# Will this change to a Trainium2 kernel pass its check?

The kernel runs 3 model parts in a row (loftr, citri, dsdec) on the 8 cores of one Trainium2 chip. It is written with Tile and Bass and kept as a source tree under src/, which a build step joins into one file. The check builds it, runs it in the instruction-level simulator with the race detector on, and compares the outputs with a reference. The source before the change passes.

## The change

~~~diff
--- a/src/dsdec/absorb.py
+++ b/src/dsdec/absorb.py
@@ -33,9 +33,11 @@
             s.act(a.copy(msg[:, :, h, 0:LATC, :], out))
         else:
             s.dve(v.tensor_copy(msg[:, :, h, 0:LATC, :], out))
-    ps = k.bank16(ROTATED)[0:ROT, 0:128]
+    ps = k.bank16(ROTATED)[:, 0:128]
     wait(nc.tensor, turned)
-    wait(v, s.pe(nc.tensor.transpose(ps, k["qr"][:, :, :].rearrange("p h e -> p (h e)"), k["ident"][:, :])))
+    for copy in range(2):
+        m = nc.tensor.transpose(ps[ROT * copy:ROT * copy + ROT], k["qr"][:, :, :].rearrange("p h e -> p (h e)"), k["ident"][:, :])
+    wait(v, s.pe(m))
     ps = ps.rearrange("p (h t) -> p h t", h=OWN_HEADS)[:, :, 0:TOKENS].rearrange("p h (s j) -> p h s j", j=SEQS)
-    s.dve(v.tensor_copy(msg[0:ROT, :, :, LATC, :].rearrange("p s h j -> p h s j"), ps))
+    s.dve(v.tensor_copy(msg[:, :, :, LATC, :].rearrange("p s h j -> p h s j"), ps))
 
--- a/src/dsdec/cache.py
+++ b/src/dsdec/cache.py
@@ -1,19 +1,19 @@
 from src.common import warm
 from src.common.sync import wait
-from src.dsdec.config import LATC, OWN_HEADS, PASTC, ROT, SEQS
+from src.dsdec.config import LATC, OWN_HEADS, PASTC, SEQS
 BANK, SPIN = {"dve": 6, "act": 7}, 4
-PIECES = [(b, c) for b in range(SEQS) for c in range(0, LATC, 2)] + [(b, LATC) for b in range(0, SEQS, 2)]
+PIECES = [(b, c) for b in range(SEQS) for c in range(0, LATC, 2)] + [(0, LATC), (2, LATC)]
 def piece(k, s, i, engine, last=(), bank=None):
     nc, (b, c) = k.nc, PIECES[i]
-    rows = ROT if c == LATC else 128
-    ps = k.bank16(bank or BANK[engine])[0:rows, :].rearrange("p (x s e) -> p x s e", x=2, s=PASTC)
+    count = min(2, SEQS // 2 - b) if c == LATC else 2
+    ps = k.bank16(bank or BANK[engine]).rearrange("p (x s e) -> p x s e", x=2, s=PASTC)[:, 0:count]
     wait(nc.tensor, *last)
-    for x in range(2):
+    for x in range(count):
         for n in range(PASTC):
             source = k["rot"][:, b + x, n, :] if c == LATC else k[f"lat{b}"][:, n, 128 * (c + x):128 * (c + x) + 128]
             m = nc.tensor.transpose(ps[:, x, n, :], source, k["ident"][:, :])
     m = s.pe(m)
-    out = k["rotT"][:, b:b + 2, :] if c == LATC else k["latT"][:, b, c:c + 2, :]
+    out = k["rotT"][:, b:b + count, :] if c == LATC else k["latT"][:, b, c:c + 2, :]
     ps = ps.rearrange("p x s e -> p x (s e)")
     if engine == "act":
         wait(nc.scalar, m)
--- a/src/dsdec/load.py
+++ b/src/dsdec/load.py
@@ -1,11 +1,12 @@
-from src.dsdec.config import PIECES, SEQS
+from src.dsdec.config import PIECES, ROT, SEQS
 def halves(k, slot, name):
     source = k.ins[name][:, :].rearrange("(h c p) n -> h p c n", h=2, p=128)
     return [(f"{slot}{i}", k[f"{slot}{i}"][:, :, :], source[i]) for i in range(2)]
 def cache(k):
     lat = k.ins["dsdec_lat_past"][:, :, :].rearrange("b (p s) c -> b p s c", p=128)
-    rot = k.ins["dsdec_rot_past"][:, :, :].rearrange("b (p s) c -> p b s c", p=128)
-    return [(f"lat{b}", k[f"lat{b}"][:, :, :], lat[b]) for b in range(SEQS)] + [("rot", k["rot"][:, :, :, :], rot)]
+    rot = k.ins["dsdec_rot_past"][:, :, :].rearrange("(i t) (p s) c -> t i p s c", t=2, p=128)
+    pairs = [("rot", k["rot"][:, i, :, ROT * t:ROT * t + ROT], rot[t, i]) for i in range(SEQS // 2) for t in range(2)]
+    return [(f"lat{b}", k[f"lat{b}"][:, :, :], lat[b]) for b in range(SEQS)] + pairs
 def by_heads(k, slot):
     return [(slot, k[slot][:, :, :, :], k.ins["dsdec_" + slot][:, :, :].rearrange("(c p) h e -> p c h e", p=128))]
 def whole(k, slot, name):
--- a/src/dsdec/plan.py
+++ b/src/dsdec/plan.py
@@ -9,9 +9,9 @@
                                                       ("w_gate", HID, "diag", 0, "up", "ffn_up"),
                                                       ("w_upd", HID, "wa", 14592, "conv", "ffn_up")) for i in range(2)]
     return lat + pairs + [
-        Slot("rot", (128, SEQS, PASTC, 64), BF16, "latn", 24576, "load", "cache"),
+        Slot("rot", (128, SEQS // 2, PASTC, 128), BF16, "latn", 24576, "load", "cache"),
         Slot("latT", (128, SEQS, LATC, 512), BF16, "latt", 0, "cache", "scores"),
-        Slot("rotT", (64, SEQS, 512), BF16, "latt", 24576, "cache", "scores"),
+        Slot("rotT", (128, SEQS // 2, 512), BF16, "latt", 24576, "cache", "scores"),
         Slot("w_kv", (128, CHUNKS, KV), BF16, "wa", 12288, "conv", "project"),
         Slot("w_uk", (128, LATC, OWN_HEADS, 128), BF16, "wa", 30720, "conv", "uk"),
         Slot("ukT", (128, OWN_HEADS, 512), BF16, "wa", 30720, "uk_out", "absorb"),
--- a/src/dsdec/run.py
+++ b/src/dsdec/run.py
@@ -3,7 +3,7 @@
 from src.common.names import ACT
 from src.common.sync import Section
 from src.dsdec import absorb, cache, context, ffn, fresh, merge, project, scores
-BESIDE_GATE, BESIDE_QUERIES = range(8, 11), range(11, 15)
+BESIDE_GATE, BESIDE_QUERIES = range(8, 11), range(11, 14)
 LATS = " ".join(f"lat{b}" for b in range(6))
 def turn_cache(k, name, numbers, spins, engines=("act", "dve")):
     with Section(k, name, **cache.touched(numbers, engines)) as s:
@@ -64,16 +64,16 @@
         merge.values(k, s)
 def out(k):
     with Section(k, "dsdec_out", pe="ones land_m w_od b2 b7", dve="xs x2s x2s16 b2") as s:
-        warm.spin(k, 11)
+        warm.spin(k, 13)
         s.early(merge.project(k, s), "x2s16")
 def ffn_up(k):
     with Section(k, "dsdec_up", pe="ones ident land_x h2Td w_gate0 w_gate1 w_upd0 w_upd1 fold small hidd b2 b3 b4 b5 b6 b7",
                  act="land_x junk small gated b5", pool="small half",
                  dve="vecs2 h2Td small gated hidd hidTd b2 b3 b4 b5 b6") as s:
-        warm.spin(k, 11)
+        warm.spin(k, 14)
         ffn.up(k, s)
 def ffn_down(k):
     with Section(k, "dsdec_down", pe="ones land_h w_downd b1 b7", dve="ys x2s b1") as s:
-        warm.spin(k, 11)
+        warm.spin(k, 13)
         ffn.down(k, s)
 
--- a/src/dsdec/scores.py
+++ b/src/dsdec/scores.py
@@ -3,13 +3,14 @@
 from src.common.sync import wait
 from src.dsdec.config import LATC, OWN_HEADS, PARTS, ROT, ROWS, SCALE, SEQS
 PAST, NEW = 2, 3
-def part(k, name, c):
-    return k[name][0:ROT, c] if c == LATC else k[name][:, c]
 def operands(k, s):
     land = landed(k).rearrange("p x c (i t) -> p t c i x", t=2)
     q32 = k["q32"][:, :, :, :].rearrange("p c (i t) x -> p t c i x", t=2)
-    even = s.dve(k.nc.vector.tensor_copy(q32[:, 0, :, :, 0:16], land[:, 0]))
-    return even, s.act(k.nc.scalar.copy(q32[:, 1, :, :, 16:32], land[:, 1]))
+    even, odd = slice(0, ROT), slice(ROT, 2 * ROT)
+    s.dve(k.nc.vector.tensor_copy(q32[:, 0, 0:LATC, :, 0:16], land[:, 0, 0:LATC]))
+    s.act(k.nc.scalar.copy(q32[:, 1, 0:LATC, :, 16:32], land[:, 1, 0:LATC]))
+    return (s.dve(k.nc.vector.tensor_copy(q32[even, 0, LATC, :, 0:16], land[even, 0, LATC])),
+            s.act(k.nc.scalar.copy(q32[odd, 1, LATC, :, 16:32], land[odd, 1, LATC])))
 def dense(k, s):
     return s.act(k.nc.scalar.copy(k["qd"][:, :, :].rearrange("p c (j x) -> p c j x", x=16), landed(k).rearrange("p x c j -> p c j x")))
 def landed(k):
@@ -20,14 +21,14 @@
     for c in range(PARTS):
         for g in range(SEQS // 2):
             j = 2 * g + t
-            cache = k["rotT"][:, j, :] if c == LATC else k["latT"][:, j, c, :]
-            m = nc.tensor.matmul(out[32 * g:32 * g + 32, :], part(k, "q32", c)[:, j, :], cache, start=t + c == 0,
+            cache = k["rotT"][:, g, :] if c == LATC else k["latT"][:, j, c, :]
+            m = nc.tensor.matmul(out[32 * g:32 * g + 32, :], k["q32"][:, c, j, :], cache, start=t + c == 0,
                                  stop=t == 1 and c == PARTS - 1, skip_group_check=True)
     return s.pe(m)
 def new(k, s, *ready):
     nc, new = k.nc, k.bank(NEW)[0:ROWS, 0:SEQS]
     wait(nc.tensor, *ready)
-    terms = [(part(k, "qd", c), k["rotnT"][:, :] if c == LATC else k["newT"][:, c, :]) for c in range(PARTS)]
+    terms = [(k["qd"][:, c], k["newT"][:, c, :]) for c in range(LATC)] + [(k["qd"][0:ROT, LATC], k["rotnT"][:, :])]
     return s.pe(chain(k, new, terms))
 def softmax(k, s, past, new):
     v, a, small = k.nc.vector, k.nc.scalar, k["small"]
--- a/src/schedule.py
+++ b/src/schedule.py
@@ -66,7 +66,7 @@
     k.stream.run("stream_query", citri_load.scale(k) + dsdec_load.early(k))
     citri.hidden(k)
     gather(k, 1, k["land_hsum"][:, :], k["msg_hsum"][:, :], "R p f -> S (R p) f")
-    dsdec.fill(k, "hT1", "sqT", "msg_q", "q32", "p32")
+    dsdec.fill(k, "hT1", "sqT", "q32", "p32")
     rows_from_first(k, 3, k["y48"][:, :, :].rearrange("p c t -> p (c t)"), k["y48s"][:, :, :].rearrange("p c t -> p (c t)"), last=True)
     k.stream.pause("y48")
     k.stream.run("stream_gate", dsdec_load.middle(k))
~~~

## Review

The change pairs two sequences in rot's 128 columns, packs rotT onto 128 partitions, drops msg_q from a fill, and cuts BESIDE_QUERIES to range(11, 14). What sections does run.py build, in what engine order, and which piece numbers does each take?

~~~text
$ cat -n src/dsdec/run.py | sed -n '1,80p'
1	from src.citri import finish, pool
2	from src.common import warm
3	from src.common.names import ACT
4	from src.common.sync import Section
5	from src.dsdec import absorb, cache, context, ffn, fresh, merge, project, scores
6	BESIDE_GATE, BESIDE_QUERIES = range(8, 11), range(11, 15)
7	LATS = " ".join(f"lat{b}" for b in range(6))
8	def turn_cache(k, name, numbers, spins, engines=("act", "dve")):
9	    with Section(k, name, **cache.touched(numbers, engines)) as s:
10	        cache.pieces(k, s, numbers, engines)
11	        warm.spin(k, spins, bank=cache.SPIN)
12	def turn_uk(k):
13	    with Section(k, "dsdec_uk", pe="w_uk ident b6 b7", act="ukT b7", dve="ukT b6") as s:
14	        cache.keys_up(k, s)
15	def fill(k, *names):
16	    with Section(k, "fill_" + names[0], pool=" ".join(names)) as s:
17	        absorb.fill(k, s, *names)
18	def query(k):
19	    with Section(k, "dsdec_query",
20	                 pe="ones land_hsum parts w_sq mean16 squeezed w_ex sqT ident hT1 w_qd0 w_qd1 w_kv qn ukT qnT qr lat4 lat5 "
21	                    "b0 b1 b2 b3 b4 b5 b6 b7",
22	                 act="vecs2 squeezed gate xdT sqT qnT msg_q latT b1 b2 b5 b6",
23	                 dve="parts mean vecs2 mean16 gate gls y48 x48 xdT hT1 small qn kvs turns qc qs qr msg_q b0 b1 b3 b4 b7",
24	                 pool="small half") as s:
25	        last, gate = pool.run(k, s)
26	        s.early(last, "w_down0 w_down1 w_down2 w_down3")
27	        m = ()
28	        for i in BESIDE_GATE:
29	            m = cache.piece(k, s, i, "act", m, bank=2)
30	            warm.spin(k, 1, bank=5)
31	        absorb.run(k, s, *project.run(k, s, finish.kept(k, s, gate)))
32	def wait_for_queries(k):
33	    lists = cache.touched(BESIDE_QUERIES)
34	    with Section(k, "dsdec_wait", pe=lists["pe"] + " pick bias2 squeezed w_ex xsel b0 b1 b3",
35	                 act=lists["act"] + " primed half b0 b3", dve=lists["dve"] + " xdT xsel xs yb ls yls sig y0p b1") as s:
36	        gate = pool.rows(k, s)
37	        s.early(gate, "sig")
38	        warm.prime(k, s, ACT.Exp)
39	        merge.residual(k, s)
40	        s.early(finish.own(k, s, gate), "y1")
41	        warm.spin(k, 5, bank=cache.SPIN)
42	        cache.pieces(k, s, BESIDE_QUERIES, spins=2)
43	def score(k):
44	    with Section(k, "dsdec_score", pe="ones q32 qd latT rotT new newT rotn rotnT ident b0 b1 b2 b3",
45	                 act="land_q land_k junk q32 qd p small b2", pool="small half",
46	                 dve="land_q land_k q32 small turns kc ks rotn g_c new newT rotnT dots owner spread b1 b2 b3") as s:
47	        ready = scores.operands(k, s)
48	        new = fresh.normed(k, s)
49	        dense = scores.dense(k, s)
50	        warm.spin(k, 2, bank=0)
51	        scores.past(k, s, 0, ready[0])
52	        turned = fresh.turned(k, s, *new)
53	        past = scores.past(k, s, 1, ready[1])
54	        scores.softmax(k, s, past, scores.new(k, s, dense, turned))
55	        warm.spin(k, 5, bank=0)
56	def attend(k):
57	    with Section(k, "dsdec_context", pe=f"p spread spreadT p32 new ctx ident {LATS} b0 b4 b5 b6",
58	                 act="spreadT primed half b5", dve="p32 ctx small msg_c b0 b4 b6") as s:
59	        context.run(k, s)
60	        warm.prime(k, s, ACT.Silu)
61	def values(k):
62	    with Section(k, "dsdec_values", pe="ones land_c w_uv b1 b7", dve="mixTd b1") as s:
63	        warm.spin(k, 11)
64	        merge.values(k, s)
65	def out(k):
66	    with Section(k, "dsdec_out", pe="ones land_m w_od b2 b7", dve="xs x2s x2s16 b2") as s:
67	        warm.spin(k, 11)
68	        s.early(merge.project(k, s), "x2s16")
69	def ffn_up(k):
70	    with Section(k, "dsdec_up", pe="ones ident land_x h2Td w_gate0 w_gate1 w_upd0 w_upd1 fold small hidd b2 b3 b4 b5 b6 b7",
71	                 act="land_x junk small gated b5", pool="small half",
72	                 dve="vecs2 h2Td small gated hidd hidTd b2 b3 b4 b5 b6") as s:
73	        warm.spin(k, 11)
74	        ffn.up(k, s)
75	def ffn_down(k):
76	    with Section(k, "dsdec_down", pe="ones land_h w_downd b1 b7", dve="ys x2s b1") as s:
77	        warm.spin(k, 11)
78	        ffn.down(k, s)
~~~

The diff keeps rot at latn 24576 and rotT at latt 24576 in plan.py. Which slots share those regions and the regions of msg_q, q32 and land_q, and until which section does each live?

~~~text
$ cat -n src/dsdec/plan.py | sed -n '1,80p'
1	from src.common.arena import Slot
2	from src.common.names import BF16, F32
3	from src.dsdec.config import (CHUNKS, HID, KV, LATC, OWN_HEADS, PAD, PART, PARTS, PASTC, QUERY, ROWS, SEQS, SLICE, TOKENS)
4	def weights():
5	    half = CHUNKS // 2
6	    lat = [Slot(f"lat{b}", (128, PASTC, 512), BF16, "latn", 4096 * b, "load", "context") for b in range(SEQS)]
7	    pairs = [Slot(f"{n}{i}", (128, half, cols), BF16, region, at + 2 * half * cols * i, first, last)
8	             for n, cols, region, at, first, last in (("w_qd", OWN_HEADS * QUERY, "wa", 0, "up", "project"),
9	                                                      ("w_gate", HID, "diag", 0, "up", "ffn_up"),
10	                                                      ("w_upd", HID, "wa", 14592, "conv", "ffn_up")) for i in range(2)]
11	    return lat + pairs + [
12	        Slot("rot", (128, SEQS, PASTC, 64), BF16, "latn", 24576, "load", "cache"),
13	        Slot("latT", (128, SEQS, LATC, 512), BF16, "latt", 0, "cache", "scores"),
14	        Slot("rotT", (64, SEQS, 512), BF16, "latt", 24576, "cache", "scores"),
15	        Slot("w_kv", (128, CHUNKS, KV), BF16, "wa", 12288, "conv", "project"),
16	        Slot("w_uk", (128, LATC, OWN_HEADS, 128), BF16, "wa", 30720, "conv", "uk"),
17	        Slot("ukT", (128, OWN_HEADS, 512), BF16, "wa", 30720, "uk_out", "absorb"),
18	        Slot("w_od", (128, CHUNKS, SLICE), BF16, "cup", 11264, "down", "merge"),
19	        Slot("w_uv", (128, LATC, OWN_HEADS, 128), BF16, "wa", 25856, "conv", "mix_d"),
20	        Slot("w_downd", (128, 8, 3, SLICE), BF16, "cdown", 0, "kept", "ffn_down"),
21	        Slot("turns", (128, 2, 32), BF16, "const", 5280, "load", "end"),
22	        Slot("g_c", (SEQS, 512), BF16, "const", 5408, "load", "end"),
23	    ]
24	def slots():
25	    w, c, d = "work", "cup", "cdown"
26	    message = OWN_HEADS * PARTS * SEQS, OWN_HEADS * LATC * SEQS
27	    return weights() + [
28	        Slot("xdT", (128, CHUNKS // 2, TOKENS), BF16, w, 0, "kept", "own_gate"),
29	        Slot("sqT", (128, CHUNKS // 2, PAD), BF16, w, 1024, "kept", "project"),
30	        Slot("xsel", (128, 2, TOKENS), BF16, w, 768, "own_gate", "own_gate"),
31	        Slot("hT1", (128, CHUNKS, PAD), BF16, w, 2048, "kept", "project"),
32	        Slot("kvs", (TOKENS, KV), F32, w, 4096, "absorb", "absorb"),
33	        Slot("land_k", (SEQS, 8, KV), F32, c, 28672, "kept", "fresh"),
34	        Slot("qn", (128, 128), BF16, w, 4384, "absorb", "absorb"),
35	        Slot("qc", (128, 2, 32), F32, w, 4640, "absorb", "absorb"),
36	        Slot("qs", (128, 2, 32), F32, w, 4896, "absorb", "absorb"),
37	        Slot("qr", (128, 2, 32), BF16, w, 5152, "absorb", "absorb"),
38	        Slot("qnT", (128, 2, PAD), BF16, w, 7616, "absorb", "absorb"),
39	        Slot("msg_q", (128, 8, message[0]), BF16, w, 5504, "kept", "absorb"),
40	        Slot("land_q", (128, 8, message[0]), BF16, w, 6496, "kept", "scores"),
41	        Slot("q32", (128, PARTS, SEQS, 32), BF16, w, 25600, "kept", "scores"),
42	        Slot("p32", (128, PASTC, SEQS, 32), BF16, w, 27520, "kept", "context"),
43	        Slot("land_x", (128, 8, PART), BF16, c, 21504, "kept", "ffn_up"),
44	        Slot("land_h", (128, 8, 3 * PAD), BF16, c, 23552, "kept", "ffn_down"),
45	        Slot("land_y", (128, 8, PART), BF16, c, 26624, "kept", "end"),
46	        Slot("land_m", (128, 8, OWN_HEADS * PAD), BF16, c, 1024, "kept", "merge"),
47	        Slot("x2s", (128, PART), F32, d, 14336, "merge", "ffn_down"),
48	        Slot("x2s16", (128, PART), BF16, d, 14848, "merge", "merge"),
49	        Slot("xs", (128, PART), BF16, d, 15104, "own_gate", "merge"),
50	        Slot("h2Td", (128, CHUNKS, PAD), BF16, d, 15360, "ffn_up", "ffn_up"),
51	        Slot("gated", (128, HID), F32, d, 17408, "ffn_up", "ffn_up"),
52	        Slot("hidd", (PAD, HID), BF16, d, 18816, "ffn_up", "ffn_up"),
53	        Slot("hidTd", (128, 3, PAD), BF16, d, 19520, "kept", "ffn_up"),
54	        Slot("ys", (128, PART), BF16, d, 19904, "ffn_down", "end"),
55	        Slot("new", (SEQS, 512), BF16, d, 20160, "fresh", "context"),
56	        Slot("newT", (128, LATC, SEQS), BF16, d, 21184, "fresh", "scores"),
57	        Slot("rotn", (SEQS, 2, 32), BF16, d, 21248, "fresh", "fresh"),
58	        Slot("rotnT", (64, SEQS), BF16, d, 21376, "fresh", "scores"),
59	        Slot("kc", (SEQS, 2, 32), F32, d, 21408, "fresh", "fresh"),
60	        Slot("ks", (SEQS, 2, 32), F32, d, 21664, "fresh", "fresh"),
61	        Slot("junk", (128, 1024), BF16, d, 21920, "fresh", "ffn_up"),
62	        Slot("dots", (ROWS, SEQS), F32, d, 23968, "scores", "scores"),
63	        Slot("spread", (ROWS, SEQS), BF16, d, 24000, "scores", "context"),
64	        Slot("spreadT", (SEQS, ROWS), BF16, d, 24032, "context", "context"),
65	        Slot("p", (ROWS, 512), BF16, d, 24224, "scores", "context"),
66	        Slot("ctx", (ROWS, 512), BF16, d, 25248, "context", "context"),
67	        Slot("msg_c", (128, 8, message[1]), BF16, d, 26272, "context", "context"),
68	        Slot("land_c", (128, 8, message[1]), BF16, c, 0, "kept", "mix_d"),
69	        Slot("mixTd", (128, OWN_HEADS, PAD), BF16, d, 27808, "kept", "mix_d"),
70	        Slot("qd", (128, PARTS, ROWS), BF16, d, 28064, "scores", "scores"),
71	    ]
~~~

The diff drops msg_q from the fill in schedule.py. In what order do the fill, the streams and the sections stand in schedule.py?

~~~text
$ cat -n src/schedule.py | sed -n '1,80p'
1	from src.citri import load as citri_load
2	from src.citri import plan as citri_plan
3	from src.citri import run as citri
4	from src.citri import taps
5	from src.common import consts, vectors
6	from src.common.exchange import gather, open_links, rows_from_first, rows_to_first, scatter
7	from src.common.names import BF16
8	from src.common.stream import Stream
9	from src.dsdec import load as dsdec_load
10	from src.dsdec import plan as dsdec_plan
11	from src.dsdec import run as dsdec
12	from src.loftr import load as loftr_load
13	from src.loftr import plan as loftr_plan
14	from src.loftr import run as loftr
15	ORDER = ["load", "norm_in", "keys", "cache", "query", "taps", "state", "mix", "attn_out", "mlp", "handover", "conv", "uk", "uk_out",
16	         "up", "down", "pool", "kept", "project", "absorb", "own_gate", "fresh", "scores", "context", "citri_out", "y1_out", "mix_d", "merge",
17	         "ffn_up", "ffn_down", "end"]
18	def slots():
19	    return consts.slots() + vectors.slots() + loftr_plan.slots() + citri_plan.slots() + dsdec_plan.slots()
20	def loads(k):
21	    nc, table = k.nc, consts.tables(k.nc)
22	    consts.load_cast(k, table)
23	    k.rank = nc.partition_id()
24	    own, side = loftr_load.rows(k)
25	    k.stream.group("rows_own", nc.sync, own)
26	    k.stream.group("rows_side", nc.sync, side)
27	    k.stream.group("vectors_early", nc.scalar, vectors.rows(k, "vec_rows", vectors.EARLY))
28	    k.stream.group("taps", nc.scalar, vectors.taps(k))
29	    k.stream.group("bias_early", nc.scalar, vectors.bias_rows(k, range(4)))
30	    k.stream.run("stream_loftr", loftr_load.weights(k, "w_k", "w_v", "w_q", "w_o") + dsdec_load.cache(k)[0:3])
31	    k.stream.group("vectors_late", nc.sync, vectors.rows(k, "vec_rows2", vectors.LATE) + vectors.bias_rows(k, range(4, 8)))
32	    k.stream.group("tables", nc.sync, consts.rest(k, table) + dsdec_load.constants(k))
33	    loftr_load.fills(k)
34	def store(k, out, landing):
35	    k.nc.sync.dma_start(out=out, in_=landing, cond=k.rank < 1)
36	def run(k):
37	    with k.tc.manual_schedule():
38	        k.stream = Stream(k)
39	        k.rows0, k.tail0, k.rows1 = (k.nc.dram_tensor(name, [8, rows, cols], BF16)[:, :, :] for name, rows, cols in (
40	            ("y0_rows", 128, 512), ("y0_tail", 32, 512), ("y1_rows", 128, 1024)))
41	        landings = [k[n][:] for n in ("land_state", "land_hsum", "x48", "y48")] + [k.rows0, k.tail0]
42	        with open_links(k, landings, 5) as k.links:
43	            first_layers(k)
44	        landings = [k[n][:] for n in ("land_q", "land_k", "land_c", "land_m", "land_x", "land_h", "land_y")]
45	        with open_links(k, landings + [k.rows1], 8) as k.links:
46	            last_layer(k)
47	def first_layers(k):
48	    loads(k)
49	    loftr.front(k)
50	    taps.by_pool(k, 2)
51	    gather(k, 0, k["land_state"][:, :, :], k["part"][:, :])
52	    taps.by_pool(k, 3)
53	    k.stream.pause("land_state")
54	    up, down = loftr_load.weights(k, "w_mup", "w_mdown")
55	    lat = dsdec_load.cache(k)
56	    k.stream.run("stream_loftr2", [lat[3], up, down])
57	    k.stream.run("stream_citri", citri_load.weights(k) + lat[4:])
58	    loftr.queries(k)
59	    taps.by_pool(k, 1)
60	    dsdec.turn_cache(k, "cache_a", range(0, 6), 3)
61	    loftr.middle(k)
62	    rows_from_first(k, 2, k["x48"][:, :, :].rearrange("p c t -> p (c t)"), k["x48s"][:, :, :].rearrange("p c t -> p (c t)"))
63	    rows_to_first(k, 4, [(lambda r: k.rows0[r], k["y0a"][:, :]), (lambda r: k.tail0[r], k["y0b"][0:32, :])], [k.rows0, k.tail0])
64	    for odd in range(2):
65	        k.nc.scalar.dma_start(out=k["y0p"][64 * odd:64 * odd + 64, :], in_=k["y0a"][odd::2, :])
66	    k.stream.run("stream_query", citri_load.scale(k) + dsdec_load.early(k))
67	    citri.hidden(k)
68	    gather(k, 1, k["land_hsum"][:, :], k["msg_hsum"][:, :], "R p f -> S (R p) f")
69	    dsdec.fill(k, "hT1", "sqT", "msg_q", "q32", "p32")
70	    rows_from_first(k, 3, k["y48"][:, :, :].rearrange("p c t -> p (c t)"), k["y48s"][:, :, :].rearrange("p c t -> p (c t)"), last=True)
71	    k.stream.pause("y48")
72	    k.stream.run("stream_gate", dsdec_load.middle(k))
73	def last_layer(k):
74	    dsdec.turn_uk(k)
75	    dsdec.query(k)
76	    dsdec.fill(k, "xs", "mixTd", "hidTd")
77	    scatter(k, 0, k["land_q"][:, :, :], k["msg_q"][:, :, :])
78	    scatter(k, 1, k["land_k"][:, :, :], k["kvs"][:, :], "R (S j) f -> S j R f")
79	    dsdec.wait_for_queries(k)
80	    k.stream.pause("land_q")
~~~

The schedule lines show the fill of msg_q and q32 on Pool at line 69, then query at 75, then the scatter of msg_q at 77. Open hazards: six rot DMAs under one name, msg_q's first writer moving, unwritten rows of msg_q or q32, piece numbering, transposes into partition 64. What does absorb.py's fill write, and does absorb.run write every element of msg_q without it?

~~~text
$ cat -n src/dsdec/absorb.py | sed -n '1,60p'
1	from src.common.sync import wait
2	from src.common.names import ALU
3	from src.dsdec.config import KV, LATC, NOPE, OWN_HEADS, PAD, PARTS, QUERY, ROT, SEQS, TOKENS
4	from src.dsdec.project import FRESH, OUT
5	from src.dsdec.rotate import rotate
6	TURNED, LATENT, ROTATED = 5, (6, 3), 4
7	def fill(k, s, *names):
8	    for name in names:
9	        s.pool(k.nc.gpsimd.memset(k[name][:, :, TOKENS:PAD] if name in ("hT1", "sqT") else k[name][:], 0.0))
10	def run(k, s, query, root, fresh):
11	    nc, v, a, factor = k.nc, k.nc.vector, k.nc.scalar, k["small"][:, 3:4]
12	    q = k.bank(OUT)[:, 0:QUERY]
13	    wait(v, query, root)
14	    m = s.dve(v.tensor_scalar(k["qn"][:, :], q[:, 0:NOPE], factor, None, ALU.mult))
15	    ps = k.bank16(TURNED)[:, 0:128]
16	    wait(nc.tensor, m)
17	    m = s.pe(nc.tensor.transpose(ps, k["qn"][:, :], k["ident"][:, :]))
18	    wait(a, m)
19	    m = s.act(a.copy(k["qnT"][:, :, :].rearrange("p h t -> p (h t)"), ps))
20	    wait(v, fresh)
21	    s.dve(v.tensor_scalar(k["kvs"][:, :], k.bank(FRESH)[0:TOKENS, 0:KV], k["small"][0:TOKENS, 3:4], None, ALU.mult))
22	    turned = rotate(k, s, q[:, NOPE:].rearrange("p (h e) -> p h e", e=32), 128, factor, k["qc"], k["qs"], k["qr"])
23	    wait(nc.tensor, m)
24	    msg = k["msg_q"][:, :, :].rearrange("p s (h c j) -> p s h c j", h=OWN_HEADS, c=PARTS)
25	    for h, bank in enumerate(LATENT):
26	        out = k.bank(bank)[:, 0:LATC * TOKENS].rearrange("p (c t) -> p c t", c=LATC)
27	        for c in range(LATC):
28	            m = nc.tensor.matmul(out[:, c, :], k["ukT"][:, h, 128 * c:128 * c + 128], k["qnT"][:, h, 0:TOKENS], start=True,
29	                                 stop=True)
30	        wait(a if h == 0 else v, s.pe(m))
31	        out = out.rearrange("p c (s j) -> p s c j", j=SEQS)
32	        if h == 0:
33	            s.act(a.copy(msg[:, :, h, 0:LATC, :], out))
34	        else:
35	            s.dve(v.tensor_copy(msg[:, :, h, 0:LATC, :], out))
36	    ps = k.bank16(ROTATED)[0:ROT, 0:128]
37	    wait(nc.tensor, turned)
38	    wait(v, s.pe(nc.tensor.transpose(ps, k["qr"][:, :, :].rearrange("p h e -> p (h e)"), k["ident"][:, :])))
39	    ps = ps.rearrange("p (h t) -> p h t", h=OWN_HEADS)[:, :, 0:TOKENS].rearrange("p h (s j) -> p h s j", j=SEQS)
40	    s.dve(v.tensor_copy(msg[0:ROT, :, :, LATC, :].rearrange("p s h j -> p h s j"), ps))
~~~

The schedule showed cache(k)[0:3], lat[3] and lat[4:] being streamed, so rot rides in lat[4:]. How does the Stream class mark tiles that have several DMAs under one name?

~~~text
$ cat -n src/common/stream.py | sed -n '1,80p'
1	RING = 4
2	class Stream:
3	    def __init__(self, k):
4	        self.k, self.next = k, 0
5	        self.ring = [k.tc.alloc_semaphore(f"stream_{i}") for i in range(RING)]
6	    def run(self, name, loads):
7	        k, engine = self.k, self.k.nc.sync
8	        done, count = {}, {}
9	        with k.tc.tile_critical(name=name, done=done):
10	            for slot, out, source in loads:
11	                sem = self.ring[self.next % RING]
12	                self.next += 1
13	                if sem.name in count:
14	                    engine.wait_ge(sem, count[sem.name])
15	                engine.dma_start(out=out, in_=source).then_inc(sem, 16)
16	                count[sem.name] = count.get(sem.name, 0) + 16
17	                done.setdefault((sem, count[sem.name]), []).append(k[slot][:])
18	    def pause(self, landing):
19	        sync = self.k.nc.sync
20	        sync.keepalive_nop([sync.lower_ap(self.k[landing][:])])
21	    def group(self, name, engine, loads):
22	        k, done = self.k, {}
23	        sem = k.tc.alloc_semaphore(name)
24	        with k.tc.tile_critical(name=name, done=done):
25	            for _, out, source in loads:
26	                engine.dma_start(out=out, in_=source).then_inc(sem, 16)
27	            done[sem, 16 * len(loads)] = [k[slot][:] for slot in dict.fromkeys(load[0] for load in loads)]
~~~

The run.py lines showed that each Section lists tiles by engine, msg_q under act and dve in dsdec_query. How does Section acquire and release a tile, and what do s.act, s.dve and wait count?

~~~text
$ cat -n src/common/sync.py | sed -n '1,80p'
1	ENGINES = ("pe", "act", "dve", "pool")
2	def lines(tc):
3	    return {e: tc.alloc_semaphore(f"line_{e}") for e in ENGINES}
4	class Section:
5	    def __init__(self, k, name, **uses):
6	        self.k, self.uses, self.done = k, uses, {}
7	        self.count = dict.fromkeys(ENGINES, 0)
8	        self.guard = k.tc.tile_critical(name=name, done=self.done)
9	    def __enter__(self):
10	        self.guard.__enter__()
11	        return self
12	    def __exit__(self, *error):
13	        if error[0] is None:
14	            for e, names in self.uses.items():
15	                assert self.count[e], f"{e} has no mark"
16	                self.early((self.k.lines[e], self.count[e]), names)
17	            assert all(e in self.uses for e in ENGINES if self.count[e]), "an engine's tensors are not listed"
18	        return self.guard.__exit__(*error)
19	    def early(self, mark, names):
20	        mark = (self.k.lines.get(mark[0], mark[0]), mark[1]) if isinstance(mark[0], str) else mark
21	        self.done.setdefault(mark, []).extend(self.k[n][:] for n in names.split())
22	    def _mark(self, engine, inst):
23	        self.count[engine] += 1
24	        inst.then_inc(self.k.lines[engine], 1)
25	        return self.k.lines[engine], self.count[engine]
26	    def pe(self, inst):
27	        return self._mark("pe", inst)
28	    def act(self, inst):
29	        return self._mark("act", inst)
30	    def dve(self, inst):
31	        return self._mark("dve", inst)
32	    def pool(self, inst):
33	        return self._mark("pool", inst)
34	def wait(engine, *marks):
35	    for sem, count in marks:
36	        engine.wait_ge(sem, count)
~~~

Stream.run lists rot's mark once per DMA over four ring semaphores, and Section counts marks from zero per section. With the change, absorb's last DVE copy writes chunk 4 of msg_q on all 128 partitions. The scores.py lines in the diff showed operands, past and new over q32, rotT and qd. How do past and new contract the rotary chunk, and how do the landing's dimensions split by parity?

~~~text
$ cat -n src/dsdec/scores.py | sed -n '1,70p'
1	from src.common.matmul import chain
2	from src.common.names import ACT, ALU, AX
3	from src.common.sync import wait
4	from src.dsdec.config import LATC, OWN_HEADS, PARTS, ROT, ROWS, SCALE, SEQS
5	PAST, NEW = 2, 3
6	def part(k, name, c):
7	    return k[name][0:ROT, c] if c == LATC else k[name][:, c]
8	def operands(k, s):
9	    land = landed(k).rearrange("p x c (i t) -> p t c i x", t=2)
10	    q32 = k["q32"][:, :, :, :].rearrange("p c (i t) x -> p t c i x", t=2)
11	    even = s.dve(k.nc.vector.tensor_copy(q32[:, 0, :, :, 0:16], land[:, 0]))
12	    return even, s.act(k.nc.scalar.copy(q32[:, 1, :, :, 16:32], land[:, 1]))
13	def dense(k, s):
14	    return s.act(k.nc.scalar.copy(k["qd"][:, :, :].rearrange("p c (j x) -> p c j x", x=16), landed(k).rearrange("p x c j -> p c j x")))
15	def landed(k):
16	    return k["land_q"][:, :, :].rearrange("p r (h c j) -> p (r h) c j", h=OWN_HEADS, c=PARTS)
17	def past(k, s, t, ready):
18	    nc, out = k.nc, k.bank(PAST)[0:ROWS, :]
19	    wait(nc.tensor, ready)
20	    for c in range(PARTS):
21	        for g in range(SEQS // 2):
22	            j = 2 * g + t
23	            cache = k["rotT"][:, j, :] if c == LATC else k["latT"][:, j, c, :]
24	            m = nc.tensor.matmul(out[32 * g:32 * g + 32, :], part(k, "q32", c)[:, j, :], cache, start=t + c == 0,
25	                                 stop=t == 1 and c == PARTS - 1, skip_group_check=True)
26	    return s.pe(m)
27	def new(k, s, *ready):
28	    nc, new = k.nc, k.bank(NEW)[0:ROWS, 0:SEQS]
29	    wait(nc.tensor, *ready)
30	    terms = [(part(k, "qd", c), k["rotnT"][:, :] if c == LATC else k["newT"][:, c, :]) for c in range(PARTS)]
31	    return s.pe(chain(k, new, terms))
32	def softmax(k, s, past, new):
33	    v, a, small = k.nc.vector, k.nc.scalar, k["small"]
34	    out = k.bank(PAST)[0:ROWS, :]
35	    wait(v, past)
36	    top = s.dve(v.tensor_reduce(small[0:ROWS, 10:11], out, AX.X, ALU.max))
37	    wait(v, new)
38	    m = s.dve(v.tensor_tensor(k["dots"][:, :], k.bank(NEW)[0:ROWS, 0:SEQS], k["owner"][:, :], ALU.mult))
39	    wait(v, m)
40	    m = s.dve(v.tensor_reduce(small[0:ROWS, 9:10], k["dots"][:, :], AX.X, ALU.add))
41	    wait(v, top, m)
42	    m = s.dve(v.tensor_scalar(small[0:ROWS, 11:12], small[0:ROWS, 10:11], small[0:ROWS, 9:10], -SCALE, ALU.max, ALU.mult))
43	    wait(a, m)
44	    s.act(a.activation(k["p"][:, :], out, ACT.Exp, bias=small[0:ROWS, 11:12], scale=SCALE, accum_out=small[0:ROWS, 12:13]))
45	    m = s.act(a.activation(small[0:ROWS, 13:14], small[0:ROWS, 9:10], ACT.Exp, bias=small[0:ROWS, 11:12], scale=SCALE))
46	    wait(v, m)
47	    s.dve(v.tensor_scalar(k["spread"][:, :], k["owner"][:, :], small[0:ROWS, 13:14], None, ALU.mult))
48	    m = s.dve(v.tensor_tensor(small[0:ROWS, 14:15], small[0:ROWS, 12:13], small[0:ROWS, 13:14], ALU.add))
49	    wait(v, m)
50	    s.dve(v.reciprocal(small[0:ROWS, 15:16], small[0:ROWS, 14:15]))
~~~

The diff transposes qr into partitions 64 to 127, which absorb.py does not do today. What do the docs say of tile_critical and of the output partitions a transpose may use?

~~~text
$ grep -rnE 'tile_critical|done=|tile_position|base partition|start partition' docs
(library or docs, not printed)
~~~

The grep named 02-tile.md lines 118 to 160 for tile_critical with done. How does a section with done wait at entry, per engine and per tile, and what happens to a tile listed under several semaphores?

~~~text
$ cat -n docs/trainium-docs/programming-models/02-tile.md | sed -n '114,172p'
(library or docs, not printed)
~~~

Line 147 of 02-tile.md counts a tile listed at more than one semaphore value in done= as done once every one of those values has been reached. The absorb lines show msg_q's first write moving from Pool's fill to Act and DVE in dsdec_query, and the plan.py lines showed msg_q in work at 5504 from kept to absorb. Which of citri/plan.py's slots in work cover bytes 5504 to 6463?

~~~text
$ cat -n src/citri/plan.py | sed -n '1,60p'
1	from src.citri.config import CHUNKS, HALF, HIDDEN, KEPT, TAPS
2	from src.common.arena import Slot
3	from src.common.names import BF16, F32
4	def slots():
5	    w, c = "work", "const"
6	    halves = (128, HALF // 2, 138)
7	    out = [Slot(f"w_up{i}", (128, CHUNKS, 512), BF16, "cup", 8192 * i, "load", "up") for i in range(4)]
8	    out += [Slot(f"w_down{i}", (128, 4, 1024), BF16, "cdown", 8192 * i, "load", "pool") for i in range(4)]
9	    return out + [
10	        Slot("xT_lo", halves, BF16, w, 15712, "handover", "conv"),
11	        Slot("xT_hi", halves, BF16, w, 16288, "handover", "conv"),
12	        Slot("diag_a", (128, 2, TAPS, 256), BF16, "wa", 0, "taps", "conv"),
13	        Slot("diag_b", (128, 2, TAPS, 256), BF16, "diag", 0, "taps", "conv"),
14	        Slot("un", (128, CHUNKS, 128), BF16, w, 0, "conv", "conv"),
15	        Slot("cstats", (128, 12), F32, w, 23040, "conv", "conv"),
16	        Slot("cstat", (128, 3), F32, w, 23104, "conv", "conv"),
17	        Slot("hTc", (128, CHUNKS, 128), BF16, w, 2048, "conv", "up"),
18	        Slot("hidc", (128, HIDDEN, 128), BF16, w, 4096, "up", "down"),
19	        Slot("hsum", (128, HIDDEN), BF16, c, 2752, "up", "up"),
20	        Slot("hsum32", (128, HIDDEN), F32, c, 4192, "up", "up"),
21	        Slot("msg_hsum", (HIDDEN, 128), BF16, w, 24768, "up", "up"),
22	        Slot("land_hsum", (128, 128), BF16, c, 6432, "load", "pool"),
23	        Slot("parts", (128, 8, HIDDEN), BF16, w, 25024, "pool", "pool"),
24	        Slot("mean", (128, CHUNKS), F32, c, 2784, "pool", "pool"),
25	        Slot("yb", (128, 1024), BF16, w, 8192, "down", "citri_out"),
26	        Slot("y1", (128, 1024), BF16, w, 10240, "citri_out", "y1_out"),
27	        Slot("squeezed", (128, 128), BF16, w, 12288, "pool", "own_gate"),
28	        Slot("mean16", (128, CHUNKS), BF16, w, 12544, "pool", "pool"),
29	        Slot("y0p", (128, 512), BF16, w, 12576, "conv", "citri_out"),
30	        Slot("ls", (128, 1024), BF16, w, 16896, "down", "citri_out"),
31	        Slot("sig", (128, 1024), BF16, w, 18944, "own_gate", "citri_out"),
32	        Slot("yls", (128, 1024), BF16, w, 20992, "own_gate", "citri_out"),
33	        Slot("y48s", (128, CHUNKS, KEPT), BF16, w, 23552, "down", "down"),
34	        Slot("x48s", (128, HALF, KEPT), BF16, w, 24320, "handover", "conv"),
35	        Slot("x48", (128, HALF, KEPT), BF16, w, 29696, "load", "kept"),
36	        Slot("y48", (128, CHUNKS, KEPT), BF16, w, 30720, "load", "kept"),
37	        Slot("gate", (128, CHUNKS), F32, w, 24704, "pool", "kept"),
38	        Slot("gls", (128, CHUNKS), F32, w, 24736, "pool", "kept"),
39	        Slot("w_sq", (128, CHUNKS, 128), BF16, "gate", 0, "load", "pool"),
40	        Slot("w_ex", (128, 1024), BF16, "gate", 2048, "load", "own_gate"),
41	    ]
~~~

The plan puts hidc in work from 4096 on, live from up to down. For sections with done=, the 02-tile.md lines say that Tile orders, at the edges of a body, accesses to tensors that alloc_sbuf_tensor_at placed on shared bytes under different names, and that inside a body the kernel orders its own instructions. The doc grep gave 01-tensor-engine.md lines 431 and 432: the output's start partition picks the column tile. Which banks do the query projections use, and is bank 4, ROTATED, free on partitions 64 to 127?

~~~text
$ cat -n src/dsdec/project.py | sed -n '1,60p'
1	from src.common import norms
2	from src.common.matmul import chain
3	from src.common.names import ACT, ALU
4	from src.common.sync import wait
5	from src.common.vectors import of
6	from src.dsdec.config import CHUNKS, EPS, KV, PAD, QUERY, TOKENS
7	OUT, FOLD, FRESH = 7, 0, 1
8	ORDER = [c + d for c in (0, 4) for d in (0, 1, 2, 3, 8, 9, 10, 11)]
9	def factor(k, s, halves):
10	    for half, ready in enumerate(halves):
11	        wait(k.nc.scalar, ready)
12	        part = slice(4 * half, 4 * half + 4)
13	        m = s.act(k.nc.scalar.activation(k["sqT"][:, part, 0:TOKENS], k["xdT"][:, part, :], ACT.Square))
14	    return m
15	def root(k, s, ready):
16	    nc, small, out = k.nc, k["small"], k.bank(FOLD)[:, 0:1]
17	    wait(nc.tensor, ready)
18	    for copy in range(2):
19	        m = chain(k, out[PAD * copy:PAD * copy + PAD, :], [(k["sqT"][:, c, :], k["ones"][:, 0:1]) for c in range(8)], shared=True)
20	    wait(nc.vector, s.pe(m))
21	    m = s.dve(nc.vector.tensor_scalar(small[:, 2:3], out, 1.0 / 1024, EPS, ALU.mult, ALU.add))
22	    return norms.root(k, s, small[:, 3:4], small[:, 2:3], k["half"][:, :], m)
23	def run(k, s, halves):
24	    nc, v, turned = k.nc, k.nc.vector, []
25	    squares = factor(k, s, halves)
26	    for half, ready in enumerate(halves):
27	        wait(v, ready)
28	        for copy in (0, 8):
29	            c = copy + 4 * half
30	            gain = of(k, "dsdec_g_a", c, 4).unsqueeze(2).to_broadcast([128, 4, TOKENS])
31	            m = s.dve(v.tensor_tensor(k["hT1"][:, c:c + 4, 0:TOKENS], k["xdT"][:, 4 * half:4 * half + 4, :], gain, ALU.mult))
32	        turned.append(m)
33	    out = k.bank(OUT)
34	    for n, c in enumerate(ORDER):
35	        if n % 8 == 0:
36	            wait(nc.tensor, turned[n // 8])
37	        if n == 12:
38	            norm = root(k, s, squares)
39	        for h in range(2):
40	            w = k[f"w_qd{c // 8}"][:, c % 8, QUERY * h:QUERY * h + QUERY]
41	            m = nc.tensor.matmul(out[PAD * h:PAD * h + PAD, 0:QUERY], k["hT1"][:, c, :], w, start=n == 0, stop=n == CHUNKS - 1,
42	                                 skip_group_check=True)
43	    query = s.pe(m)
44	    return query, norm, s.pe(chain(k, k.bank(FRESH)[0:PAD, 0:KV], [(k["hT1"][:, c, :], k["w_kv"][:, c, :]) for c in range(CHUNKS)]))
~~~

project.py line 41 already writes matmuls at an output partition of PAD times h. Bank 4 in dsdec_query is the open point, with ROTATED 4 written on partitions 64 to 127 by the change. Which lines of src/dsdec take a bank, and does another user of bank 4 lie in that section?

~~~text
$ grep -rnE 'bank(16)?\(|^[A-Z_, ]+ = .*[0-9]|bank=' src/dsdec
src/dsdec/fresh.py:6:TURN = 1
src/dsdec/fresh.py:18:    nc, v, ps = k.nc, k.nc.vector, k.bank16(TURN)
src/dsdec/absorb.py:6:TURNED, LATENT, ROTATED = 5, (6, 3), 4
src/dsdec/absorb.py:12:    q = k.bank(OUT)[:, 0:QUERY]
src/dsdec/absorb.py:15:    ps = k.bank16(TURNED)[:, 0:128]
src/dsdec/absorb.py:21:    s.dve(v.tensor_scalar(k["kvs"][:, :], k.bank(FRESH)[0:TOKENS, 0:KV], k["small"][0:TOKENS, 3:4], None, ALU.mult))
src/dsdec/absorb.py:26:        out = k.bank(bank)[:, 0:LATC * TOKENS].rearrange("p (c t) -> p c t", c=LATC)
src/dsdec/absorb.py:36:    ps = k.bank16(ROTATED)[0:ROT, 0:128]
src/dsdec/config.py:1:SEQS, TOKENS, HEADS, OWN_HEADS = 6, 48, 16, 2
src/dsdec/config.py:2:PAD = 64
src/dsdec/config.py:3:WIDTH, CHUNKS = 2048, 16
src/dsdec/config.py:4:NOPE, ROT = 128, 64
src/dsdec/config.py:6:LAT, LATC = 512, 4
src/dsdec/config.py:7:PAST, PASTC = 512, 4
src/dsdec/config.py:8:KV = (512 + ROT) // 8
src/dsdec/config.py:9:PARTS = LATC + 1
src/dsdec/config.py:11:SLICE, PART = WIDTH // 8, 128
src/dsdec/config.py:12:HID = 352
src/dsdec/config.py:13:PIECES = (128, 128, 96)
src/dsdec/config.py:14:SCALE = 0.072168784
src/dsdec/config.py:15:EPS = 1e-6
src/dsdec/project.py:7:OUT, FOLD, FRESH = 7, 0, 1
src/dsdec/project.py:8:ORDER = [c + d for c in (0, 4) for d in (0, 1, 2, 3, 8, 9, 10, 11)]
src/dsdec/project.py:16:    nc, small, out = k.nc, k["small"], k.bank(FOLD)[:, 0:1]
src/dsdec/project.py:33:    out = k.bank(OUT)
src/dsdec/project.py:44:    return query, norm, s.pe(chain(k, k.bank(FRESH)[0:PAD, 0:KV], [(k["hT1"][:, c, :], k["w_kv"][:, c, :]) for c in range(CHUNKS)]))
src/dsdec/merge.py:6:MIX, OUT, TURN = 1, 2, 1
src/dsdec/merge.py:8:    nc, v, ps = k.nc, k.nc.vector, k.bank16(TURN)
src/dsdec/merge.py:18:    out = k.bank(MIX)[:, 0:OWN_HEADS * TOKENS].rearrange("p (h t) -> p h t", h=OWN_HEADS)
src/dsdec/merge.py:26:    out = k.bank(OUT)[:, 0:PART]
src/dsdec/run.py:6:BESIDE_GATE, BESIDE_QUERIES = range(8, 11), range(11, 15)
src/dsdec/run.py:7:LATS = " ".join(f"lat{b}" for b in range(6))
src/dsdec/run.py:11:        warm.spin(k, spins, bank=cache.SPIN)
src/dsdec/run.py:29:            m = cache.piece(k, s, i, "act", m, bank=2)
src/dsdec/run.py:30:            warm.spin(k, 1, bank=5)
src/dsdec/run.py:41:        warm.spin(k, 5, bank=cache.SPIN)
src/dsdec/run.py:50:        warm.spin(k, 2, bank=0)
src/dsdec/run.py:55:        warm.spin(k, 5, bank=0)
src/dsdec/ffn.py:6:TURN, GATED, FOLD, HIDDEN, OUT = (3, 4), 5, 6, 2, 1
src/dsdec/ffn.py:13:    nc, small, out = k.nc, k["small"], k.bank(FOLD)[:, 0:1]
(62 lines in all)
~~~

config.py gives SEQS 6, LATC 4, PASTC 4. In the printed src/dsdec lines, bank 4 in dsdec_query shows up for ROTATED alone, but the src/dsdec list was cut. 01-tensor-engine.md lines 431 and 432 take the column tile from the output's start partition. Does the changed kernel pass the check?

## Verdict

1. The change stores two sequences' rotary keys on 128 partitions, sends rotary queries twice, drops msg_q's fill, renumbers rotary pieces and lengthens three spins.
2. Loads: six rot DMAs replace one. stream.py line 17 lists rot under each ring value; Tile calls a tile finished when all its keys are reached. rot stays 3072 bytes (3x4x128x2); rotT needs 3072 (3x512x2).
3. Pieces 12 and 13 replace 12 to 14 (6x2 = 12 latent pieces). range(11, 14) covers them.
4. msg_q: Pool's fill came after hidc (work 4096 to 8191). Now Act and DVE write first in dsdec_query; Tile orders such aliases at section edges. Absorb writes 128 partitions, both heads and all five chunks, so nothing unwritten is scattered.
5. q32: its fill remains. For even sequences partitions 64 to 127 of chunk 4 stay zero, for odd ones 0 to 63, so the contraction over 128 adds zero products. Each engine's second mark counts both copies; past waits for it.
6. Transpose to partition 64: column tiles follow the output; project.py line 41 does so with matmuls. Absorb's wait follows the second transpose; that it covers the first is likely, by PE order.
7. The heaviest risk, that transpose with bank 4, is left open by the cut list. It likely passes.

Forecast: passes.

## The check

~~~text
tile_stack_loftr_citri_dsdec.py: 48 modules, 1695 lines
Relative error of output 0 in the simulator: 2.714e-03
Relative error of output 1 in the simulator: 3.326e-03
Relative error of output 2 in the simulator: 4.614e-03
1 passed
~~~

## What the pass rests on

The run passed, so each engine's second mark sufficed. The order that scores.past takes from operands is the candidate to remove. How do the lines of operands and past read now?

~~~text
$ cat -n src/dsdec/scores.py | sed -n '1,32p'
1	from src.common.matmul import chain
2	from src.common.names import ACT, ALU, AX
3	from src.common.sync import wait
4	from src.dsdec.config import LATC, OWN_HEADS, PARTS, ROT, ROWS, SCALE, SEQS
5	PAST, NEW = 2, 3
6	def operands(k, s):
7	    land = landed(k).rearrange("p x c (i t) -> p t c i x", t=2)
8	    q32 = k["q32"][:, :, :, :].rearrange("p c (i t) x -> p t c i x", t=2)
9	    even, odd = slice(0, ROT), slice(ROT, 2 * ROT)
10	    s.dve(k.nc.vector.tensor_copy(q32[:, 0, 0:LATC, :, 0:16], land[:, 0, 0:LATC]))
11	    s.act(k.nc.scalar.copy(q32[:, 1, 0:LATC, :, 16:32], land[:, 1, 0:LATC]))
12	    return (s.dve(k.nc.vector.tensor_copy(q32[even, 0, LATC, :, 0:16], land[even, 0, LATC])),
13	            s.act(k.nc.scalar.copy(q32[odd, 1, LATC, :, 16:32], land[odd, 1, LATC])))
14	def dense(k, s):
15	    return s.act(k.nc.scalar.copy(k["qd"][:, :, :].rearrange("p c (j x) -> p c j x", x=16), landed(k).rearrange("p x c j -> p c j x")))
16	def landed(k):
17	    return k["land_q"][:, :, :].rearrange("p r (h c j) -> p (r h) c j", h=OWN_HEADS, c=PARTS)
18	def past(k, s, t, ready):
19	    nc, out = k.nc, k.bank(PAST)[0:ROWS, :]
20	    wait(nc.tensor, ready)
21	    for c in range(PARTS):
22	        for g in range(SEQS // 2):
23	            j = 2 * g + t
24	            cache = k["rotT"][:, g, :] if c == LATC else k["latT"][:, j, c, :]
25	            m = nc.tensor.matmul(out[32 * g:32 * g + 32, :], k["q32"][:, c, j, :], cache, start=t + c == 0,
26	                                 stop=t == 1 and c == PARTS - 1, skip_group_check=True)
27	    return s.pe(m)
28	def new(k, s, *ready):
29	    nc, new = k.nc, k.bank(NEW)[0:ROWS, 0:SEQS]
30	    wait(nc.tensor, *ready)
31	    terms = [(k["qd"][:, c], k["newT"][:, c, :]) for c in range(LATC)] + [(k["qd"][0:ROT, LATC], k["rotnT"][:, :])]
32	    return s.pe(chain(k, new, terms))
~~~

Run.py lines 47 to 53 put fresh.normed between operands and the first past, and fresh.turned before the second. Does fresh.py make the PE wait on a DVE or Act count that would cover a missing mark of the rotary copies?

~~~text
$ cat -n src/dsdec/fresh.py | sed -n '1,30p'
1	from src.common import norms, turn
2	from src.common.names import ACT, ALU
3	from src.common.sync import wait
4	from src.dsdec.config import EPS, LAT, LATC, ROT, SEQS
5	from src.dsdec.rotate import rotate
6	TURN = 1
7	def normed(k, s):
8	    nc, v, small = k.nc, k.nc.vector, k["small"]
9	    down = k["land_k"][:, :, :].rearrange("j r c -> j (r c)")
10	    sq = s.act(nc.scalar.activation(k["junk"][0:SEQS, 0:LAT], down[:, 0:LAT], ACT.Square, accum_out=small[0:SEQS, 5:6]))
11	    angle = down[:, LAT:].rearrange("p (h e) -> p h e", e=32)
12	    turned = rotate(k, s, angle, SEQS, 1.0, k["kc"], k["ks"], k["rotn"])
13	    wait(v, sq)
14	    m = s.dve(v.tensor_scalar(small[0:SEQS, 6:7], small[0:SEQS, 5:6], 1.0 / LAT, EPS, ALU.mult, ALU.add))
15	    wait(v, norms.root(k, s, small[0:SEQS, 7:8], small[0:SEQS, 6:7], k["half"][0:SEQS, :], m))
16	    return s.dve(v.scalar_tensor_tensor(k["new"][:, :], down[:, 0:LAT], small[0:SEQS, 7:8], k["g_c"][:, :], ALU.mult, ALU.mult)), turned
17	def turned(k, s, new, rotated):
18	    nc, v, ps = k.nc, k.nc.vector, k.bank16(TURN)
19	    wait(nc.tensor, new, rotated)
20	    turn.blocks(k, lambda c: ps[:, 8 * c:8 * c + SEQS], k["new"], range(LATC), slice(0, SEQS))
21	    wait(v, s.pe(nc.tensor.transpose(ps[0:ROT, 32:32 + SEQS], k["rotn"][:, :, :].rearrange("p h e -> p (h e)"),
22	                                     k["ident"][0:SEQS, 0:SEQS])))
23	    s.dve(v.tensor_copy(k["newT"][:, :, :], ps[:, 0:32].rearrange("p (c j) -> p c j", j=8)[:, :, 0:SEQS]))
24	    return s.dve(v.tensor_copy(k["rotnT"][:, :], ps[0:ROT, 32:32 + SEQS]))
~~~

The mark returned by the second even copy guards chunk 4 of q32 for the first past. Where is RaceCondition described?

~~~text
$ grep -rnE 'RaceCondition|race detector' docs
(library or docs, not printed)
~~~

Scores.py lines 12 and 20 make the first past wait for the DVE mark of the chunk 4 copy; fresh.normed shows no PE wait before it. Does handing back the mark of line 10 instead leave chunk 4 unordered?

In the changed kernel DVE writes the even sequences of q32 by two copies, chunks 0 to 3 on line 10 of scores.py and chunk 4 on line 12. The first past waits for the mark of line 12, count 2, which covers both. With the mark of line 10, count 1, PE may read chunk 4 in its matmuls of line 25 while DVE still writes it: no PE wait for the copy of line 12 shows up before them in operands, normed or past. The kernel should then fail with a data race on q32 between DVE's copy and PE's matmul.

~~~diff
--- a/src/dsdec/scores.py
+++ b/src/dsdec/scores.py
@@ -7,9 +7,10 @@
     land = landed(k).rearrange("p x c (i t) -> p t c i x", t=2)
     q32 = k["q32"][:, :, :, :].rearrange("p c (i t) x -> p t c i x", t=2)
     even, odd = slice(0, ROT), slice(ROT, 2 * ROT)
-    s.dve(k.nc.vector.tensor_copy(q32[:, 0, 0:LATC, :, 0:16], land[:, 0, 0:LATC]))
+    first = s.dve(k.nc.vector.tensor_copy(q32[:, 0, 0:LATC, :, 0:16], land[:, 0, 0:LATC]))
     s.act(k.nc.scalar.copy(q32[:, 1, 0:LATC, :, 16:32], land[:, 1, 0:LATC]))
-    return (s.dve(k.nc.vector.tensor_copy(q32[even, 0, LATC, :, 0:16], land[even, 0, LATC])),
+    s.dve(k.nc.vector.tensor_copy(q32[even, 0, LATC, :, 0:16], land[even, 0, LATC]))
+    return (first,
             s.act(k.nc.scalar.copy(q32[odd, 1, LATC, :, 16:32], land[odd, 1, LATC])))
 def dense(k, s):
     return s.act(k.nc.scalar.copy(k["qd"][:, :, :].rearrange("p c (j x) -> p c j x", x=16), landed(k).rearrange("p x c j -> p c j x")))
~~~

Data race: the race detector likely raises RaceCondition on q32 between the DVE copy of scores.py line 12 and a PE matmul of past in dsdec_score, since a count of 1 orders chunks 0 to 3 but not chunk 4.

~~~text
tile_stack_loftr_citri_dsdec.py: 48 modules, 1696 lines
E   concourse.bass_interp.WorkerRaceCondition: Worker process crashed during simulation: 1 (exit code 1), 2 (exit code 1), 3 (exit code 1), 4 (exit code 1), 6 (exit code 1), 7 (exit code 1), 8 (exit code 1)
E   Worker 1 raised bass_rust.RaceCondition: Single-core race (core 0)
E   READ(timed_kernel/q32_228) without proper synchronization with prior op WRITE(timed_kernel/q32_228) which is DVE instruction #135, but this READ is only synchronized with DVE instructions through #134.
E   Prior Instruction I-4561 : DVE TensorCopy out=[dt.bfloat16@timed_kernel/q32_228_set+768:[[960, 64], [64, 3], [1, 16]]] in=[dt.bfloat16@timed_kernel/land_q_227_set+24:[[480, 64], [2, 3], [30, 16]]]  update:S[line_dve]++1 layer=timed_kernel
E   Current Instruction I-4591 :  PE Matmult wait:S[DMAHW0_88]>=16 out=[dt.float32@bank2_set:[[512, 32], [1, 512]]] in=[dt.bfloat16@timed_kernel/rotT_206_set:[[1536, 128], [1, 512]], dt.bfloat16@timed_kernel/q32_228_set+768:[[960, 128], [1, 32]]] start_tensor_calc=False stop_tensor_calc=False tile_size=(128, 32) tile_position=(0, 0)  layer=timed_kernel
E   Prior WRITE AP: PhysicalAccessPattern(ap=[[960, 64], [64, 3], [1, 16]], offset=768, dtype=dt.bfloat16, dynamic_ap_info=None, memref='timed_kernel/q32_228', memsetref='timed_kernel/q32_228_set', shape_register=None, bass_ap=None)
E   Current READ AP: PhysicalAccessPattern(ap=[[960, 128], [1, 32]], offset=768, dtype=dt.bfloat16, dynamic_ap_info=None, memref='timed_kernel/q32_228', memsetref='timed_kernel/q32_228_set', shape_register=None, bass_ap=None)
E   Shadow view of prior WRITE:1504
E   Shadow view of current READ:1562
E   Prior Instruction Traceback:
E     File "test_sim_stack_loftr_citri_dsdec.py", line 1161, in test_tile_stack_loftr_citri_dsdec
E       _rtest()
E     File "test_sim_stack_loftr_citri_dsdec.py", line 867, in test_tile_stack_loftr_citri_dsdec
E       _ret = tile_stack_loftr_citri_dsdec_kernel(tc, ins, outs)
E     File "src/main.py:18, in tile_stack_loftr_citri_dsdec_kernel
E       schedule__run(common_kernel__Kernel(tc, ins, outs, schedule__slots(), schedule__ORDER))
E     File "src/schedule.py:46, in schedule__run
E       schedule__last_layer(k)
E     File "src/schedule.py:84, in schedule__last_layer
E       dsdec_run__score(k)
E     File "src/dsdec/run.py:47, in dsdec_run__score
E       ready = dsdec_scores__operands(k, s)
E     File "src/dsdec/scores.py:12, in dsdec_scores__operands
E       s.dve(k.nc.vector.tensor_copy(q32[even, 0, dsdec_config__LATC, :, 0:16], land[even, 0, dsdec_config__LATC]))
E   Current Instruction Traceback:
E     File "test_sim_stack_loftr_citri_dsdec.py", line 1161, in test_tile_stack_loftr_citri_dsdec
E       _rtest()
E     File "test_sim_stack_loftr_citri_dsdec.py", line 867, in test_tile_stack_loftr_citri_dsdec
E       _ret = tile_stack_loftr_citri_dsdec_kernel(tc, ins, outs)
E     File "src/main.py:18, in tile_stack_loftr_citri_dsdec_kernel
E       schedule__run(common_kernel__Kernel(tc, ins, outs, schedule__slots(), schedule__ORDER))
E     File "src/schedule.py:46, in schedule__run
E       schedule__last_layer(k)
E     File "src/schedule.py:84, in schedule__last_layer
E       dsdec_run__score(k)
E     File "src/dsdec/run.py:51, in dsdec_run__score
E       dsdec_scores__past(k, s, 0, ready[0])
E     File "src/dsdec/scores.py:26, in dsdec_scores__past
E       m = nc.tensor.matmul(out[32 * g:32 * g + 32, :], k["q32"][:, c, j, :], cache, start=t + c == 0,
E   caused by RuntimeError: in instruction I-4591: OpDebugInfo(OpDebugInfoData { op_name: None, tensorizer_id: None, filename: Some("tile_stack_loftr_citri_dsdec.py"), lineno: Some(1014), bass_funcname: Some("dsdec_scores__past"), kernel_name: Some("test_tile_stack_loftr_citri_dsdec:timed_kernel"), 
E   (The other workers' errors are in this exception's `raised`, and on stderr.)
1 failed
~~~

## Why

In src/dsdec/scores.py the changed operands writes the even sequences of q32 with two DVE copies, chunks 0 to 3 and then chunk 4, each raising line_dve by one. Its first return value is the second copy's mark, and the first past makes PE wait for it before the matmuls that read q32. With the first copy's mark returned instead, worker 1 raised RaceCondition: PE's read of q32 was synchronized with DVE only through #134, while the chunk 4 copy was #135. The runs do not isolate the odd sequences' Act mark, q32's zero fill, the six rot loads, the doubled transpose or msg_q's dropped fill. In these runs, the check passed where the first past waited for the mark of the last DVE copy into q32's even sequences, and failed where it waited for an earlier copy's.

Read before the verdict: src/dsdec/run.py:1-80, src/dsdec/plan.py:1-80, src/schedule.py:1-80, src/dsdec/absorb.py:1-60, src/common/stream.py:1-80, src/common/sync.py:1-80, src/dsdec/scores.py:1-70, docs/trainium-docs/programming-models/02-tile.md:114-172, src/citri/plan.py:1-60, src/dsdec/project.py:1-60.
